# Will this change to a Trainium2 kernel pass its check?

The kernel runs 4 model parts in a row (lintf, samvit, mingru, tinystar) on the 8 cores of one Trainium2 chip. It is written with Tile and Bass and kept as a source tree under src/, which a build step joins into one file. The check builds it, runs it in the instruction-level simulator with the race detector on, and compares the outputs with a reference. The source before the change passes.

## The change

~~~diff
--- a/src/samvit/attend.py
+++ b/src/samvit/attend.py
@@ -20,7 +20,7 @@
     t, cols = p.t, p.t("s.cols")
     x = t("s.x").rearrange("p a f -> p (a f)")
     m = p.dve.tensor_copy(t("s.x"), t("l.pair")[:, bass.ds(side, 1), :])
-    spin(p, 4, 8, m)
+    spin(p, 4, 2, m)
     root = statistics(p, x, C.CHUNKS, t("stat"), t("mean"), t("root")[:, 0:1], C.EPS, m)
     xn = centred(p, t("s.xn")[:, 0:512], x, t("mean"), t("root")[:, 0:1], root)
     turned = turn(p, t("s.xn")[:, 0:512], (0, 1), (REPEATED[0:3], REPEATED[3:6]), xn)
--- a/src/schedule.py
+++ b/src/schedule.py
@@ -42,15 +42,16 @@
             core = nc.sync.partition_id()
             fill(p, core)
             consts.make(p)
+            nc.gpsimd.remote_dma_hostgen_rebase()
             k, mine = l_attend.stage(p)
             states = exchange.gather(p, "states", t("l.states"), t("l.mine").rearrange("p j f -> p (j f)"), mine)
             p.stream.through("s.own", after=states.here)
             y = l_mlp.stage(p, l_mix.stage(p, k, states))
+            warm.spin(p, 0, 10)
             rows = exchange.swap(p, "rows", t("l.pair")[:, 0, :], t("l.pair")[:, 1, :], y)
             p.stream.through("t.kn", after=rows.here)
-        with p.section("samvit_early"):
+        with p.section("samvit"):
             s_attend.prepare(p)
-        with p.section("samvit"):
             qk, v = s_attend.stage(p, side)
             m_windows.prepare(p)
             mT = s_scores.stage(p, qk, v)
@@ -80,13 +81,13 @@
             mT = t_attend.stage(p, q, *kv)
             h2 = t_mlp.project(p, mT)
             h2s = exchange.gather(p, "h2s", t("t.h2s"), t("t.h2T").rearrange("p k r -> p (k r)"), h2)
-            exchange.gather(p, "y2", p.gathered["y2"], t("m.y2"), h2)
             p.stream.hold(h2s.here)
         with tc.If(core == 0):
             outputs.by_rank(p, p.outs[0], p.gathered["y0"])
             outputs.by_fours(p, p.outs[1], p.gathered["y1"], 0, 16, 0)
         with p.section("tinystar_mlp"):
             shares = exchange.scatter(p, "shares", t("t.shares"), t("t.part"), t_mlp.stage(p, h2s), "R p (S c) -> S p R c")
+            exchange.gather(p, "y2", p.gathered["y2"], t("m.y2"), None)
             exchange.gather(p, "all", t("t.all"), t("t.y"), t_total.stage(p, shares))
         outputs.by_fours(p, p.outs[2], p.gathered["y2"], 7, 3, 0)
         outputs.by_fours(p, p.outs[2], p.gathered["y2"], 0, 7, 3)
~~~

## Review

The change shortens a spin in src/samvit/attend.py, adds a hostgen rebase and a spin in src/schedule.py, merges section samvit_early into samvit, and moves the y2 gather. What does src/schedule.py hold around these lines before the change?

~~~text
$ cat -n src/schedule.py | sed -n '1,80p'
1	from contextlib import ExitStack
2	from src.common import consts, exchange, outputs, slots, warm
3	from src.common.program import Program
4	from src.lintf import attend as l_attend
5	from src.lintf import loads as l_loads
6	from src.lintf import mix as l_mix
7	from src.lintf import mlp as l_mlp
8	from src.lintf import plan as l_plan
9	from src.mingru import loads as m_loads
10	from src.mingru import mlp as m_mlp
11	from src.mingru import plan as m_plan
12	from src.mingru import scan as m_scan
13	from src.mingru import windows as m_windows
14	from src.samvit import attend as s_attend
15	from src.samvit import loads as s_loads
16	from src.samvit import mlp as s_mlp
17	from src.samvit import plan as s_plan
18	from src.samvit import scores as s_scores
19	from src.tinystar import attend as t_attend
20	from src.tinystar import keys as t_keys
21	from src.tinystar import loads as t_loads
22	from src.tinystar import mlp as t_mlp
23	from src.tinystar import plan as t_plan
24	from src.tinystar import query as t_query
25	from src.tinystar import total as t_total
26	PLAN = [*consts.PLAN, *slots.PLAN, *l_plan.PLAN, *s_plan.PLAN, *m_plan.PLAN, *t_plan.PLAN]
27	def fill(p, core):
28	    first, second = s_loads.batches(p, core)
29	    m_own, m_late = m_loads.batches(p)
30	    vec, kn, vn, t_first, t_late = t_loads.batches(p, core)
31	    for batches in (first, [kn], second, m_own, m_late, [vec], t_first, [vn], t_late):
32	        p.stream.add(batches)
33	def run(tc, ins, outs):
34	    with ExitStack() as stack, tc.manual_schedule():
35	        p = Program(tc, ins, outs, PLAN, stack)
36	        t, nc = p.t, p.nc
37	        p.stream.add(l_loads.batches(p))
38	        side = nc.vector.snap(nc.vector.partition_id() // 4)
39	        p.gathered = slots.gathered(p)
40	        with p.section("lintf"):
41	            p.stream.through("l.up0")
42	            core = nc.sync.partition_id()
43	            fill(p, core)
44	            consts.make(p)
45	            k, mine = l_attend.stage(p)
46	            states = exchange.gather(p, "states", t("l.states"), t("l.mine").rearrange("p j f -> p (j f)"), mine)
47	            p.stream.through("s.own", after=states.here)
48	            y = l_mlp.stage(p, l_mix.stage(p, k, states))
49	            rows = exchange.swap(p, "rows", t("l.pair")[:, 0, :], t("l.pair")[:, 1, :], y)
50	            p.stream.through("t.kn", after=rows.here)
51	        with p.section("samvit_early"):
52	            s_attend.prepare(p)
53	        with p.section("samvit"):
54	            qk, v = s_attend.stage(p, side)
55	            m_windows.prepare(p)
56	            mT = s_scores.stage(p, qk, v)
57	            heads = exchange.swap(p, "heads", t("s.other"), t("s.mT").rearrange("p j r -> p (j r)"), mT)
58	            p.stream.through("m.wo", after=heads.here)
59	            s_mlp.early(p, mT)
60	            part = s_mlp.stage(p, heads)
61	            halves = exchange.scatter(p, "halves", t("s.halves"), t("s.part"), part, "R (m S j) c -> S (R m j) c", m=4, j=4)
62	            p.stream.through("m.gate", after=halves.here)
63	        with p.section("mingru"):
64	            m_scan.prepare(p)
65	            t_keys.turn(p, range(0, 12), (4, 5, 6, 7), t_keys.double(p))
66	            piece, y1 = m_windows.stage(p, None)
67	            pieces = exchange.gather(p, "pieces", t("m.pieces"), t("m.piece").rearrange("p k r -> p (k r)"), piece)
68	            p.stream.through("m.up", after=pieces.here)
69	            exchange.to_first(p, "outs", [(p.gathered["y0"], t("l.pair")[:, 1, :]), (p.gathered["y1"], t("m.y1"))], y1)
70	            warm.spin(p, 1, 9)
71	            g = m_scan.stage(p, pieces)
72	            trail = exchange.scatter(p, "trail", t("m.gT"), t("m.g"), g)
73	            p.stream.through("t.down", after=trail.here)
74	            m_mlp.early(p)
75	            warm.spin(p, 1, 6)
76	            m_mlp.stage(p, trail)
77	        with p.section("tinystar"):
78	            t_query.prepare(p)
79	            q, kv = t_query.stage(p)
80	            mT = t_attend.stage(p, q, *kv)
~~~

The file src/schedule.py showed that line 46 gathers states, line 49 swaps rows, and section samvit_early holds the single call s_attend.prepare. What does the exchange module do on each engine for gather, swap, scatter and to_first, and which semaphores does it use?

~~~text
$ cat -n src/common/exchange.py | sed -n '1,80p'
1	from concourse.libnrt import CoreAddress, get_dma_mask_from_physical, logical_to_physical_core_id
2	from concourse.replica_groups import get_cc_xor_peer_info
3	from src.common.isa import GROUP
4	from src.common.lanes import Mark
5	CORES_PER_NODE = 128
6	TO_FIRST = 4 * 16 + 4 * 8
7	class Sent:
8	    def __init__(self, here, there):
9	        self.here, self.there = here, there
10	def _semaphores(p, name):
11	    return [p.tc.alloc_semaphore(f"{name}_{end}", fresh=True) for end in ("in", "out")]
12	def _track(p, arrived, n, dst, sent, m, src):
13	    p.foreign += [(arrived, n, dst), (sent, m, src)]
14	    return Sent(Mark(sent, m), Mark(arrived, n))
15	def flat(marks):
16	    if isinstance(marks, (list, tuple)):
17	        return [m for part in marks for m in flat(part)]
18	    return [] if marks is None else [marks]
19	def _broadcast(p, name, dst, src, ready, **how):
20	    arrived, sent = _semaphores(p, name)
21	    pool, last = p.nc.gpsimd, flat(ready)
22	    p.pool.after(last[:-1])
23	    if not p.entered:
24	        how["bir_kernel_barrier"], p.entered = GROUP, True
25	    trigger = pool.remote_dma_broadcast_einops(dst, src, remote_sem=arrived, local_sem=sent, **how)
26	    if last:
27	        trigger.wait_op(last[-1].sem, last[-1].count, "sem-ge")
28	    return _track(p, arrived, trigger.ins.remote_sem_inc(), dst, sent, pool.remote_dma_broadcast_local_sem_inc, src)
29	def gather(p, name, every, mine, ready):
30	    return _broadcast(p, name, every, mine, ready, repeat="R p f -> S p R f")
31	def scatter(p, name, out, mine, ready, pattern="R p S f -> S p R f", **sizes):
32	    return _broadcast(p, name, out, mine, ready, rearrange=pattern, sizes=sizes or None)
33	def swap(p, name, theirs, mine, ready):
34	    arrived, sent = _semaphores(p, name)
35	    pool = p.nc.gpsimd
36	    for arm in pool.switch_core_id(n=CORES_PER_NODE):
37	        peer = get_cc_xor_peer_info(arm.logical, 4)
38	        pool.wait_ge(ready.sem, ready.count)
39	        pool.remote_dma(theirs, mine, remote_sem=arrived, local_sem=sent, pid=peer.peer_pid, routing_id=peer.peer_routing_id, dma_engine_mask=peer.peer_dma_mask)
40	    n = bin(peer.peer_dma_mask).count("1")
41	    return _track(p, arrived, n, theirs, sent, n, mine)
42	def to_first(p, name, pieces, ready):
43	    arrived, sent = _semaphores(p, name)
44	    pool = p.nc.gpsimd
45	    for arm in pool.switch_core_id(n=CORES_PER_NODE):
46	        rank = arm.logical % 8
47	        here, there = (logical_to_physical_core_id(k) for k in (arm.logical, arm.logical - rank))
48	        first, mask = CoreAddress.from_physical(there), get_dma_mask_from_physical(here, there)
49	        for m in flat(ready):
50	            pool.wait_ge(m.sem, m.count)
51	        for gathered, mine in pieces:
52	            pool.remote_dma(gathered[:, rank, :], mine, remote_sem=arrived, local_sem=sent, pid=first.pnc, routing_id=first.rid, dma_engine_mask=mask)
53	        own = len(pieces) * bin(mask).count("1")
54	        if rank:
55	            pool.nop().then_inc(arrived, len(pieces) * TO_FIRST)
56	        if own < len(pieces) * 16:
57	            pool.nop().then_inc(sent, len(pieces) * 16 - own)
58	    for gathered, mine in pieces:
59	        p.foreign += [(arrived, len(pieces) * TO_FIRST, gathered), (sent, len(pieces) * 16, mine)]
~~~

The section helper and the exits matter for the merge of samvit_early into samvit. What does src/common/program.py do when a section opens and closes?

~~~text
$ cat -n src/common/program.py | sed -n '1,80p'
1	from contextlib import contextmanager
2	from src.common.arena import Arena
3	from src.common.lanes import EPOCH, Lane
4	from src.common.stream import Stream
5	class Bank:
6	    def __init__(self, ap):
7	        self.ap, self.free = ap, None
8	class Program:
9	    def __init__(self, tc, ins, outs, plan, stack):
10	        self.tc, self.nc = tc, tc.nc
11	        nc = tc.nc
12	        self.ins = {k: v[tuple(slice(None) for _ in v.shape)] for k, v in ins.items()}
13	        self.outs = [v[:, :] for v in outs]
14	        engines = dict(pe=nc.tensor, act=nc.scalar, dve=nc.vector, pool=nc.gpsimd)
15	        self.lanes = {k: Lane(k, e, tc.alloc_semaphore("lane_" + k)) for k, e in engines.items()}
16	        self.pe, self.act, self.dve, self.pool = (self.lanes[k] for k in engines)
17	        self.arena = Arena(tc, plan, stack)
18	        self.pairs = self.arena.pairs
19	        self.bank = [Bank(self.pairs[i // 2][:, i % 2, :]) for i in range(8)]
20	        self.stream = Stream(self)
21	        self.entered = False
22	    def t(self, name):
23	        return self.arena.ap(name)
24	    @contextmanager
25	    def section(self, name):
26	        done = {}
27	        EPOCH[0] += 1
28	        with self.tc.tile_critical(name=name, done=done):
29	            for lane in self.lanes.values():
30	                lane.begin()
31	            for bank in self.bank:
32	                bank.free = None
33	            self.stream.begin()
34	            self.finished, self.foreign = {}, []
35	            yield
36	            self.stream.finish(done)
37	            for sem, count, ap in self.foreign:
38	                done.setdefault((sem, count), []).append(whole(ap))
39	            for lane in self.lanes.values():
40	                assert lane.covered, f"{name}: the last instructions of {lane.name} raise nothing"
41	                if lane.count:
42	                    late = [whole(a) for n, a in lane.touched.items() if n not in self.finished]
43	                    done.setdefault((lane.sem, lane.count), []).extend(late)
44	            for tensor, mark in self.finished.values():
45	                done.setdefault((mark.sem, mark.count), []).append(tensor)
46	    def finish(self, ap, mark):
47	        self.finished[ap.tensor.name] = (whole(ap), mark)
48	def whole(ap):
49	    t = ap.tensor
50	    return t[tuple(slice(None) for _ in t.shape)]
~~~

program.py lines 27 to 45 reset bank.free, lanes and stream per section. The change alters the spin of src/samvit/attend.py and the section of prepare. What do prepare, norm and stage issue there, on which banks?

~~~text
$ cat -n src/samvit/attend.py | sed -n '1,75p'
1	from concourse import bass
2	from src.common.isa import ALU, FN
3	from src.common.mm import bias_row, chain, cols_by, rows_by
4	from src.common.norm import centred, statistics
5	from src.common.turn import bf16, scaled, turn
6	from src.common.vectors import JOINED, REPEATED, SIX, columns
7	from src.common.warm import spin
8	from src.samvit import config as C
9	EVEN, ODD = 5, 6
10	Q_BANKS, K_BANKS = (2, 3, 7), (0, 1, 2)
11	def prepare(p):
12	    t = p.t
13	    p.act.engine.preload_act_table(FN.Exp)
14	    parts = [(t("s.wide"), JOINED), (t("s.wide"), SIX), (t("s.tall"), [slice(0, 128)])]
15	    p.cols_s = columns(p, t("s.cols"), parts, 7, None, p.act)
16	    p.dve.tensor_scalar(t("s.half")[:2, :], t("s.rows")[:2, :], 0.5, None, ALU.mult)
17	    for par, b in enumerate((EVEN, ODD)):
18	        chain(p, p.bank[b].ap[:, 0:384], [(t("flip"), t("s.hank")[:, par::2, :])], part="first")
19	def norm(p, side):
20	    t, cols = p.t, p.t("s.cols")
21	    x = t("s.x").rearrange("p a f -> p (a f)")
22	    m = p.dve.tensor_copy(t("s.x"), t("l.pair")[:, bass.ds(side, 1), :])
23	    spin(p, 4, 8, m)
24	    root = statistics(p, x, C.CHUNKS, t("stat"), t("mean"), t("root")[:, 0:1], C.EPS, m)
25	    xn = centred(p, t("s.xn")[:, 0:512], x, t("mean"), t("root")[:, 0:1], root)
26	    turned = turn(p, t("s.xn")[:, 0:512], (0, 1), (REPEATED[0:3], REPEATED[3:6]), xn)
27	    marks = []
28	    for lane, bank in ((p.dve, 0), (p.act, 1)):
29	        for n in range(3):
30	            i = 3 * bank + n
31	            m = scaled(p, lane, t("s.hT")[:, i, :], bf16(p.bank[bank])[:, n * 128 : n * 128 + 128],
32	                       C.column(cols, C.TILES_A, i, C.GAIN_A), C.column(cols, C.TILES_A, i, C.BIAS_A), [turned[bank], p.cols_s])
33	        p.bank[bank].free = m
34	        marks.append(m)
35	    return marks
36	def project(p, hT):
37	    t, cols = p.t, p.t("s.cols")
38	    vb = p.bank[4]
39	    for j in range(3):
40	        s = slice(j * 128, j * 128 + 128)
41	        qb, kb = p.bank[Q_BANKS[j]], p.bank[K_BANKS[j]]
42	        q = chain(p, qb.ap[:, 0:128], cols_by(t("s.hT"), t("s.wq"), s), [hT, qb.free])
43	        q = p.dve.after(q).tensor_scalar(t("s.qT")[:, j, :], qb.ap[:, 0:128], cols[:, C.BIAS_Q + j : C.BIAS_Q + j + 1], C.SCALE, ALU.add, ALU.mult)
44	        k = chain(p, kb.ap[:, 0:128], cols_by(t("s.hT"), t("s.wk"), s), kb.free)
45	        k = p.act.after(k).activation(t("s.kT")[:, j, :], kb.ap[:, 0:128], FN.Identity, bias=cols[:, C.BIAS_K + j : C.BIAS_K + j + 1])
46	        qb.free, kb.free = q, k
47	    v = chain(p, vb.ap[:, 0:384], rows_by(t("s.hT"), t("s.wv"), slice(0, 384)) + [bias_row(p, t("s.rows"), C.ROW_V, slice(0, 384), 128)])
48	    v = p.dve.after(v).tensor_copy(t("s.v"), vb.ap[:, 0:384].rearrange("p (h f) -> p h f", h=6))
49	    vb.free = v
50	    return [q, k], v
51	def stage(p, side):
52	    return project(p, norm(p, side))
~~~

The diff adds a hostgen rebase on gpsimd, which src/common/exchange.py does not show. Where do the libraries define it and call it?

~~~text
$ grep -rnE 'hostgen_rebase|hostgen' lib/concourse
(library or docs, not printed)
~~~

The last part of src/schedule.py decides where the y2 gather stood and who reads gathered y2. What follows line 80?

~~~text
$ cat -n src/schedule.py | sed -n '77,110p'
77	        with p.section("tinystar"):
78	            t_query.prepare(p)
79	            q, kv = t_query.stage(p)
80	            mT = t_attend.stage(p, q, *kv)
81	            h2 = t_mlp.project(p, mT)
82	            h2s = exchange.gather(p, "h2s", t("t.h2s"), t("t.h2T").rearrange("p k r -> p (k r)"), h2)
83	            exchange.gather(p, "y2", p.gathered["y2"], t("m.y2"), h2)
84	            p.stream.hold(h2s.here)
85	        with tc.If(core == 0):
86	            outputs.by_rank(p, p.outs[0], p.gathered["y0"])
87	            outputs.by_fours(p, p.outs[1], p.gathered["y1"], 0, 16, 0)
88	        with p.section("tinystar_mlp"):
89	            shares = exchange.scatter(p, "shares", t("t.shares"), t("t.part"), t_mlp.stage(p, h2s), "R p (S c) -> S p R c")
90	            exchange.gather(p, "all", t("t.all"), t("t.y"), t_total.stage(p, shares))
91	        outputs.by_fours(p, p.outs[2], p.gathered["y2"], 7, 3, 0)
92	        outputs.by_fours(p, p.outs[2], p.gathered["y2"], 0, 7, 3)
93	        nc.scalar.dma_start(out=p.outs[3], in_=t("t.all").rearrange("p s c -> p (s c)"))
~~~

schedule.py lines 77 and 83 show that the y2 gather stood in tinystar. Hazards: (a) the rebase may be illegal or clash, (b) s.half and cols_s marks may lose a section wait, (c) m.y2 is sent without a mark. For hazard (c): where is m.y2 placed, written and read, and which lines name gathered tiles and t.y, t.all, t.part, t.shares?

~~~text
$ grep -rnE 'm\.y2|"y2"|gathered|t\.part|t\.shares|"t\.y|t\.all' src
src/tinystar/query.py:30:    x = t("m.y2")[:B, :]
src/tinystar/total.py:4:    m = p.dve.after(shares.there).tensor_reduce(t("t.sum"), t("t.shares").rearrange("p r c -> p c r"), X, ALU.add)
src/tinystar/total.py:5:    return p.dve.after(m).tensor_copy(t("t.y"), t("t.sum"))
src/tinystar/mlp.py:30:        marks.append(p.dve.after(m).tensor_copy(t("t.part")[:, C.COLS[c]], out) if c == 0 else p.act.after(m).copy(t("t.part")[:, C.COLS[c]], out))
src/tinystar/plan.py:51:        ("t.part", (96, 768), BF16),
src/tinystar/plan.py:52:        ("t.y", (96, 96), BF16),
src/tinystar/residual.py:10:        steps = [(t("ident")[:B, :B], t("m.y2")[:B, C.CHUNKS[c]]), bias_row(p, t("t.rows"), C.ROW_O, C.COLS[c], B)]
src/schedule.py:39:        p.gathered = slots.gathered(p)
src/schedule.py:69:            exchange.to_first(p, "outs", [(p.gathered["y0"], t("l.pair")[:, 1, :]), (p.gathered["y1"], t("m.y1"))], y1)
src/schedule.py:83:            exchange.gather(p, "y2", p.gathered["y2"], t("m.y2"), h2)
src/schedule.py:86:            outputs.by_rank(p, p.outs[0], p.gathered["y0"])
src/schedule.py:87:            outputs.by_fours(p, p.outs[1], p.gathered["y1"], 0, 16, 0)
src/schedule.py:89:            shares = exchange.scatter(p, "shares", t("t.shares"), t("t.part"), t_mlp.stage(p, h2s), "R p (S c) -> S p R c")
src/schedule.py:90:            exchange.gather(p, "all", t("t.all"), t("t.y"), t_total.stage(p, shares))
src/schedule.py:91:        outputs.by_fours(p, p.outs[2], p.gathered["y2"], 7, 3, 0)
src/schedule.py:92:        outputs.by_fours(p, p.outs[2], p.gathered["y2"], 0, 7, 3)
src/schedule.py:93:        nc.scalar.dma_start(out=p.outs[3], in_=t("t.all").rearrange("p s c -> p (s c)"))
src/common/slots.py:11:    ("t.shares", (96, 8, 96), BF16),
src/common/slots.py:12:    ("t.all", (96, 8, 96), BF16),
src/common/slots.py:14:OUTPUTS = {"y0": (128, 8, 512), "y1": (64, 8, 768), "y2": (40, 8, 512)}
src/common/slots.py:15:def gathered(p):
src/common/slots.py:16:    return {n: p.nc.dram_tensor("gathered_" + n, list(s), BF16)[:, :, :] for n, s in OUTPUTS.items()}
src/common/outputs.py:1:def by_rank(p, out, gathered):
src/common/outputs.py:2:    p.nc.sync.dma_start(out=out.rearrange("(r p) f -> p r f", p=128), in_=gathered)
src/common/outputs.py:3:def by_fours(p, out, gathered, first, count, at):
src/common/outputs.py:5:    mine = gathered.rearrange("(m j) r f -> m j r f", j=4)
src/common/exchange.py:51:        for gathered, mine in pieces:
src/common/exchange.py:52:            pool.remote_dma(gathered[:, rank, :], mine, remote_sem=arrived, local_sem=sent, pid=first.pnc, routing_id=first.rid, dma_engine_mask=mask)
src/common/exchange.py:58:    for gathered, mine in pieces:
src/common/exchange.py:59:        p.foreign += [(arrived, len(pieces) * TO_FIRST, gathered), (sent, len(pieces) * 16, mine)]
src/mingru/mlp.py:37:    return p.dve.after(m).tensor_copy(t("m.y2"), residual(p))
src/mingru/plan.py:45:        ("m.y2", (40, 512), BF16),
~~~

The grep showed src/mingru/mlp.py line 37 writes m.y2 and src/mingru/plan.py line 45 places it. Up to which stage does the plan keep m.y2, and at which offset?

~~~text
$ cat -n src/mingru/plan.py | sed -n '1,60p'
1	from src.common.arena import pack
2	from src.common.isa import BF16, F32
3	FIRST, A, G, M, T = "l_attend", "m_scan", "m_gates", "m_mlp", "t_attend"
4	PLAN = [
5	    *pack("const", 8608, (FIRST, M), [
6	        ("m.vec", (2, 128), BF16),
7	        ("m.cols", (128, 3), F32),
8	        ("m.rows", (1, 512), BF16),
9	        ("m.ga", (64, 512), BF16),
10	        ("m.gm", (40, 512), BF16),
11	        ("m.fold", (128, 64), BF16),
12	        ("m.order", (64, 40), BF16),
13	    ]),
14	    *pack("w3", 0, (FIRST, M), [
15	        ("m.wy", (128, 4, 128), BF16),
16	        ("m.wu", (128, 4, 128), BF16),
17	        ("m.wf", (128, 4, 128), BF16),
18	        ("m.wo", (128, 8, 512), BF16),
19	    ]),
20	    *pack("w1", 0, ("s_attend", M), [
21	        ("m.gate", (128, 4, 1536), BF16),
22	        ("m.up", (128, 4, 1536), BF16),
23	        ("m.down", (128, 12, 512), BF16),
24	    ]),
25	    *pack("act", 0, (A, T), [("m.y1", (64, 768), BF16)]),
26	    *pack("act", 2048, (A, M), [
27	        ("m.total", (64, 2), F32),
28	        ("m.junk", (64, 512), BF16),
29	        ("m.xn", (64, 512), BF16),
30	        ("m.piece", (128, 4, 48), BF16),
31	    ]),
32	    *pack("act", 5120, (A, M), [
33	        ("m.th", (128, 320), F32),
34	        ("m.keep", (128, 320), F32),
35	        ("m.feed", (128, 320), F32),
36	        ("m.trail", (128, 320), F32),
37	        ("m.side", (128, 320), F32),
38	        ("m.g", (128, 8, 40), BF16),
39	    ]),
40	    *pack("act", 12288, (A, T), [
41	        ("m.xn2", (40, 512), BF16),
42	        ("m.h2T", (128, 4, 40), BF16),
43	        ("m.sg", (128, 12, 40), F32),
44	        ("m.hid", (128, 12, 40), BF16),
45	        ("m.y2", (40, 512), BF16),
46	    ]),
47	]
~~~

Hazard (c) needs the other side: which tinystar tiles share bytes with m.y2, and in which stages?

~~~text
$ cat -n src/tinystar/plan.py | sed -n '1,75p'
1	from src.common.arena import pack
2	from src.common.isa import BF16, F32
3	FIRST, A, M, S = "l_attend", "t_attend", "t_mlp", "t_sum"
4	PLAN = [
5	    *pack("const", 12192, (FIRST, S), [
6	        ("t.wide", (4, 768), BF16),
7	        ("t.tall", (9, 128), BF16),
8	        ("t.cols", (128, 58), F32),
9	        ("t.rows", (4, 768), BF16),
10	        ("t.eighth", (2, 768), BF16),
11	        ("t.pick", (12, 96), F32),
12	        ("t.sel", (12, 96), BF16),
13	        ("t.swap", (128, 128), BF16),
14	    ]),
15	    *pack("w4", 0, (FIRST, A), [
16	        ("t.kn", (128, 12, 6, 64), BF16),
17	        ("t.vn", (128, 12, 6, 64), BF16),
18	        ("t.kT", (128, 12, 3, 128), BF16),
19	    ]),
20	    *pack("w1", 36864, ("s_attend", A), [
21	        ("t.wq", (128, 6, 768), BF16),
22	        ("t.wk", (128, 6, 2, 64), BF16),
23	        ("t.wv", (128, 6, 64), BF16),
24	    ]),
25	    *pack("w2", 20480, ("m_scan", S), [
26	        ("t.wo", (128, 6, 768), BF16),
27	        ("t.up", (128, 6, 384), BF16),
28	        ("t.down", (128, 3, 768), BF16),
29	    ]),
30	    *pack("act", 2048, (A, S), [
31	        ("t.xn", (12, 768), BF16),
32	        ("t.hT", (128, 6, 12), BF16),
33	        ("t.hf", (128, 6, 12), F32),
34	        ("t.qT", (128, 6, 12), BF16),
35	        ("t.qq", (128, 12, 32), BF16),
36	        ("t.vnew", (12, 64), BF16),
37	        ("t.top", (128, 3), F32),
38	        ("t.tot", (128, 3, 2), F32),
39	        ("t.inv", (128, 3), F32),
40	        ("t.mix", (128, 3, 64), BF16),
41	        ("t.mT", (128, 6, 12), BF16),
42	        ("t.h2T", (128, 6, 12), BF16),
43	        ("t.x1", (12, 768), BF16),
44	        ("t.hid", (128, 3, 96), BF16),
45	    ]),
46	    *pack("w2", 0, (A, S), [
47	        ("t.pr", (128, 3, 2, 384), BF16),
48	        ("t.prT", (128, 3, 6, 128), BF16),
49	    ]),
50	    *pack("w2", 9216, (M, S), [
51	        ("t.part", (96, 768), BF16),
52	        ("t.y", (96, 96), BF16),
53	        ("t.sum", (96, 96), F32),
54	    ]),
55	]
~~~

m.y2 lies in act at 12288 + 1024 + 320 + 1920 + 960 = 16512 to 17536, while the tinystar act pack starts at 2048 and holds small tiles. Hazard (a): the search pointed to lib/concourse/tile.py line 659. What do the lines around it ask for before the next reset?

~~~text
$ cat -n lib/concourse/tile.py | sed -n '635,700p'
(library or docs, not printed)
~~~

tile.py lines 655 to 666, on sends that count their completion on a local_sem= slot, ask for an executed wait for everything sent on that slot before the next reset. Whether other tiles in act or recv lie over m.y2 is open. Which regions and stages do the slots of src/common/slots.py use?

~~~text
$ cat -n src/common/slots.py | sed -n '1,20p'
1	from src.common.arena import pack
2	from src.common.isa import BF16
3	PLAN = pack("recv", 0, ("l_attend", "t_sum"), [
4	    ("l.states", (128, 8, 260), BF16),
5	    ("l.pair", (128, 2, 512), BF16),
6	    ("s.other", (128, 384), BF16),
7	    ("s.halves", (128, 768), BF16),
8	    ("m.pieces", (128, 8, 192), BF16),
9	    ("m.gT", (128, 8, 40), BF16),
10	    ("t.h2s", (128, 8, 72), BF16),
11	    ("t.shares", (96, 8, 96), BF16),
12	    ("t.all", (96, 8, 96), BF16),
13	])
14	OUTPUTS = {"y0": (128, 8, 512), "y1": (64, 8, 768), "y2": (40, 8, 512)}
15	def gathered(p):
16	    return {n: p.nc.dram_tensor("gathered_" + n, list(s), BF16)[:, :, :] for n, s in OUTPUTS.items()}
~~~

slots.py uses recv and DRAM, so m.y2 in act stays untouched by those. Left is s.half of hazard (b): what does the PE wait for before the chain in src/samvit/mlp.py reads it?

~~~text
$ cat -n src/samvit/mlp.py | sed -n '10,54p'
10	def halves(p, pair):
11	    return [p.pairs[pair][:, 0, :], p.pairs[pair][:, 1, 0:256]]
12	def early(p, mT):
13	    t, x = p.t, p.t("s.x").rearrange("p a f -> p (a f)")
14	    for c, out in enumerate(halves(p, RESIDUAL)):
15	        cols = C.COLS[c]
16	        steps = [(t("ident"), x[:, C.CHUNKS[c]]), bias_row(p, t("s.rows"), C.ROW_O, cols, 128)]
17	        steps += [(t("s.mT")[:, k, :], t("s.own")[:, k, cols], mT) for k in range(3)]
18	        chain(p, out, steps, [p.bank[2].free, p.bank[3].free], part="first")
19	def projected(p, heads):
20	    t = p.t
21	    other = t("s.other").rearrange("p (k r) -> p k r", k=3)
22	    for c, out in enumerate(halves(p, RESIDUAL)):
23	        x1 = chain(p, out, [(other[:, k, :], t("s.far")[:, k, C.COLS[c]]) for k in range(3)], [heads.there, p.stream.mark("s.far")], part="next")
24	    return x1
25	def norm(p, x1):
26	    t, cols = p.t, p.t("s.cols")
27	    row = p.pairs[RESIDUAL][:, :, :].rearrange("p a f -> p (a f)")[:, 0:768]
28	    root = statistics(p, row, C.COLS, t("stat"), t("mean"), t("root")[:, 0:1], C.EPS, x1)
29	    xn = centred_halves(p, t("s.xn"), p.pairs[RESIDUAL][:, :, :], t("mean"), t("root")[:, 0:1], t("root")[:, 1:2], root)
30	    turned = turn(p, t("s.xn"), (0, 6), (SIX[0:3], SIX[3:6]), xn)
31	    marks = []
32	    for lane, bank, m0, first in ((p.dve, 0, turned[0], 0), (p.act, 6, turned[1], 3)):
33	        for n in range(3):
34	            k = first + n
35	            m = scaled(p, lane, t("s.h2T")[:, k, :], bf16(p.bank[bank])[:, n * 128 : n * 128 + 128],
36	                       C.column(cols, C.TILES_M, k, C.GAIN_M), C.column(cols, C.TILES_M, k, C.BIAS_M), m0)
37	        p.bank[bank].free = m
38	        marks.append(m)
39	    xh = p.act.after(xn).activation(t("s.xh"), row, FN.Copy, scale=0.5)
40	    return marks, xh
41	def stage(p, heads):
42	    t = p.t
43	    p.act.engine.preload_act_table(FN.Gelu_apprx_tanh)
44	    x1 = projected(p, heads)
45	    spin(p, 4, 6)
46	    h2, xh = norm(p, x1)
47	    hid = up_gelu(p, t("s.hid"), t("s.h2T"), t("s.up"), t("s.cols"), C.BIAS_UP, (0, 1, 6, 7), h2, [p.stream.mark("s.up0", "s.up1", "s.up2")] * 3)
48	    for c, out in enumerate(halves(p, PARTIAL)):
49	        steps = [bias_row(p, t("s.half"), C.ROW_DOWN, C.COLS[c], 128)]
50	        steps += [(t("s.hid")[:, j, :], t("s.down")[:, j, C.COLS[c]], hid[j], p.stream.mark(f"s.down{j // 6}")) for j in range(12)]
51	        m = chain(p, out, steps, p.bank[4 + c].free)
52	        m = p.dve.after(m, xh).tensor_tensor(t("s.part")[:, C.COLS[c]], out, t("s.xh")[:, C.COLS[c]], ALU.add)
53	    return m
~~~

The chain at samvit/mlp.py line 51 reads s.half, named at line 49. Well before it, the chain at attend.py line 42 is handed hT, the marks of norm, and those of the vector engine among them come after its s.half write (attend.py lines 16 and 28 to 35). Left open are what a second reset compiles to and how Tile places section waits. Does the changed kernel pass the check?

## Verdict

1. The change shortens a samvit spin, which keeps its mark m on bank 4, adds a bank 0 spin and a ring reset in lintf, merges samvit_early into samvit, and sends y2 in tinystar_mlp without a mark.
2. Merge: s.half lost the section boundary, but the chain at attend.py line 42 is handed hT, which holds later marks of the vector engine (attend.py lines 28 to 35), before samvit/mlp.py line 49. s.cols has p.cols_s at attend.py line 32, now of the same epoch.
3. y2: m.y2 sits in act at 16512 to 17536, span to t_attend. The tinystar act tiles start at 2048 and sum to about 6 KB, and the other tinystar_mlp tiles are in w2, recv and const. The writer (mingru/mlp.py line 37) precedes the section; Tile's entry wait is likely. Its completion is tracked before lines 91 and 92 by exchange.py line 13.
4. Reset: it precedes the first send, the gather of states, so no send is open (tile.py lines 655 to 666). How the compiler treats it beside its own reset was not read: open, the heaviest risk, likely harmless.

Forecast: passes.

## The check

~~~text
tile_stack_lintf_samvit_mingru_tinystar.py: 45 modules, 1478 lines
Relative error of output 0 in the simulator: 2.730e-03
Relative error of output 1 in the simulator: 4.127e-03
Relative error of output 2 in the simulator: 5.113e-03
Relative error of output 3 in the simulator: 6.109e-03
1 passed
~~~

## What the pass rests on

The changed kernel passed with relative errors up to 6.109e-03, which does not say why. The merge makes p.cols_s a mark of the same epoch at attend.py line 32. Do statistics and centred wait for the scalar engine anyway, which would order the s.cols copy?

~~~text
$ cat -n src/common/norm.py | sed -n '1,30p'
1	from src.common.isa import ALU, FN
2	def statistics(p, x, chunks, stat, mean, root, eps, ready):
3	    dve, rows = p.dve, x.shape[0]
4	    for i, c in enumerate(chunks):
5	        m = dve.after(ready).bn_stats(stat[:rows, i, :], x[:, c])
6	    m = dve.after(m).bn_aggr(mean[:rows, :], stat[:rows, : len(chunks), :])
7	    m = dve.after(m).tensor_scalar(root[:rows, :], mean[:rows, 1:2], eps, None, ALU.add)
8	    return p.pool.after(m).tensor_tensor(root[:rows, :], root[:rows, :], p.t("half")[:rows, :], ALU.pow)
9	def centred(p, out, x, mean, root, mark):
10	    rows = x.shape[0]
11	    return p.dve.after(mark).tensor_scalar(out, x, mean[:rows, 0:1], root[:rows, :], ALU.subtract, ALU.mult)
12	def centred_halves(p, out, pair, mean, root, shift, mark):
13	    rows = out.shape[0]
14	    low = p.dve.after(mark).tensor_scalar(out[:, 0:512], pair[:, 0, :], mean[:rows, 0:1], root[:rows, :], ALU.subtract, ALU.mult)
15	    m = p.pool.after(mark).tensor_tensor(shift[:rows, :], mean[:rows, 0:1], root[:rows, :], ALU.mult)
16	    m = p.pool.after(m).tensor_scalar(shift[:rows, :], shift[:rows, :], -1.0, None, ALU.mult)
17	    high = p.act.after(m).activation(out[:, 512:768], pair[:, 1, 0:256], FN.Identity, bias=shift[:rows, :], scale=root[:rows, :])
18	    return [low, high]
19	def mean_square(p, x, junk, total, root, eps, ready):
20	    rows, n = x.shape[0], x.shape[1]
21	    m = p.act.after(ready).activation(junk, x, FN.Square, accum_out=total[:rows, :])
22	    m = p.dve.after(m).tensor_scalar(root[:rows, :], total[:rows, :], 1.0 / n, eps, ALU.mult, ALU.add)
23	    return p.pool.after(m).tensor_tensor(root[:rows, :], root[:rows, :], p.t("half")[:rows, :], ALU.pow)
~~~

The other path: do turn and scaled in src/common/turn.py wait for anything of the scalar engine besides the mark passed in?

~~~text
$ cat -n src/common/turn.py | sed -n '1,30p'
1	from src.common.isa import ALU, BF16, FN
2	def bf16(bank, rows=128):
3	    return bank.ap.bitcast(BF16)[:rows, :]
4	def turn(p, src, banks, tiles, ready):
5	    rows, marks = src.shape[0], []
6	    ident = p.t("ident")[:rows, :rows]
7	    for b, ks in zip(banks, tiles):
8	        dst = bf16(p.bank[b])
9	        for n, s in enumerate(ks):
10	            last = n == len(ks) - 1
11	            lane = p.pe.after(ready, p.bank[b].free)
12	            m = (lane if last else lane.quiet).transpose(dst[:, n * rows : (n + 1) * rows], src[:, s], ident)
13	        marks.append(m)
14	    return marks
15	def scaled(p, lane, out, src, gain, bias, mark):
16	    if lane is p.dve:
17	        if bias is None:
18	            return lane.after(mark).tensor_scalar(out, src, gain, None, ALU.mult)
19	        return lane.after(mark).tensor_scalar(out, src, gain, bias, ALU.mult, ALU.add)
20	    return lane.after(mark).activation(out, src, FN.Identity, bias=0.0 if bias is None else bias, scale=gain)
~~~

norm.py lines 3 to 11 use the vector engine and the pool, and turn.py line 11 waits on the passed mark and bank.free; neither path takes a scalar-engine mark. Does dropping p.cols_s at src/samvit/attend.py line 32 leave the s.cols reads unordered?

The merge puts the scalar engine's copy into s.cols (vectors.py line 32) and the vector engine's scaled reads (attend.py line 31) in one section, with no section boundary between. The mark p.cols_s is now of the current epoch and makes the vector engine wait for that copy. The paths through statistics, centred and turn carry marks of the vector engine, the pool and the PE. Without p.cols_s the vector engine should read gains and biases that nothing orders after the copy.

~~~diff
--- a/src/samvit/attend.py
+++ b/src/samvit/attend.py
@@ -29,7 +29,7 @@
         for n in range(3):
             i = 3 * bank + n
             m = scaled(p, lane, t("s.hT")[:, i, :], bf16(p.bank[bank])[:, n * 128 : n * 128 + 128],
-                       C.column(cols, C.TILES_A, i, C.GAIN_A), C.column(cols, C.TILES_A, i, C.BIAS_A), [turned[bank], p.cols_s])
+                       C.column(cols, C.TILES_A, i, C.GAIN_A), C.column(cols, C.TILES_A, i, C.BIAS_A), [turned[bank]])
         p.bank[bank].free = m
         marks.append(m)
     return marks
~~~

Likely a data race: the build should pass, and the race detector should raise RaceCondition on s.cols between the scalar engine's copy and the vector engine's first scaled read in samvit norm.

~~~text
tile_stack_lintf_samvit_mingru_tinystar.py: 45 modules, 1478 lines
E   concourse.bass_interp.WorkerRaceCondition: Worker process crashed during simulation: 2 (exit code 1), 3 (exit code 1)
E   Worker 2 raised bass_rust.RaceCondition: Single-core race (core 1)
E   READ(timed_kernel/s.cols_990) without proper synchronization with prior op WRITE(timed_kernel/s.cols_990) which is Activation instruction #41, but this READ is only synchronized with Activation instructions through #40.
E   Prior Instruction I-1005 : ACT TensorCopy wait:S[lane_pe]>=29 out=[dt.float32@timed_kernel/s.cols_990_set:[[66, 128], [1, 66]]] in=[dt.bfloat16@pair3_set+1024:[[2048, 128], [1, 66]]]  update:S[lane_act]++1 layer=timed_kernel
E   Current Instruction I-1036 : DVE TensorScalarPtr wait:S[lane_pe]>=34 out=[dt.bfloat16@timed_kernel/s.hT_1034_set:[[768, 128], [1, 128]]] in=[dt.bfloat16@pair0_set:[[2048, 128], [1, 128]], dt.float32@timed_kernel/s.cols_990_set:[[66, 128], [1, 1]], dt.float32@timed_kernel/s.cols_990_set+1:[[66, 128], [1, 1]]] op0=AluOpType.mult reverse0=False op1=AluOpType.add reverse1=False apply_transpose=False is_tensor_scalar_addr=False is_scalar_tensor_tensor=False is_tensor_tensor_scan=False negate_second_output=False  update:S[lane_dve]++1 layer=timed_kernel
E   Prior WRITE AP: PhysicalAccessPattern(ap=[[66, 128], [1, 66]], offset=0, dtype=dt.float32, dynamic_ap_info=None, memref='timed_kernel/s.cols_990', memsetref='timed_kernel/s.cols_990_set', shape_register=None, bass_ap=None)
E   Current READ AP: PhysicalAccessPattern(ap=[[66, 128], [1, 1]], offset=0, dtype=dt.float32, dynamic_ap_info=None, memref='timed_kernel/s.cols_990', memsetref='timed_kernel/s.cols_990_set', shape_register=None, bass_ap=None)
E   Shadow view of prior WRITE:416
E   Shadow view of current READ:435
E   Prior Instruction Traceback:
E     File "test_sim_stack_lintf_samvit_mingru_tinystar.py", line 1161, in test_tile_stack_lintf_samvit_mingru_tinystar
E       _rtest()
E     File "test_sim_stack_lintf_samvit_mingru_tinystar.py", line 867, in test_tile_stack_lintf_samvit_mingru_tinystar
E       _ret = tile_stack_lintf_samvit_mingru_tinystar_kernel(tc, ins, outs)
E     File "src/main.py:16, in tile_stack_lintf_samvit_mingru_tinystar_kernel
E       schedule__run(tc, ins, outs)
E     File "src/schedule.py:54, in schedule__run
E       samvit_attend__prepare(p)
E     File "src/samvit/attend.py:15, in samvit_attend__prepare
E       p.cols_s = common_vectors__columns(p, t("s.cols"), parts, 7, None, p.act)
E     File "src/common/vectors.py:32, in common_vectors__columns
E       out = lane.after(m).copy(cols[:, 0:at], src) if lane is p.act else lane.after(m).tensor_copy(cols[:, 0:at], src)
E     File "src/common/lanes.py:38, in <lambda>
E       return lambda *args, **how: self.issue(op, True, args, how)
E     File "src/common/lanes.py:30, in issue
E       inst = getattr(self.engine, op)(*args, **how)
E   Current Instruction Traceback:
E     File "test_sim_stack_lintf_samvit_mingru_tinystar.py", line 1161, in test_tile_stack_lintf_samvit_mingru_tinystar
E       _rtest()
E     File "test_sim_stack_lintf_samvit_mingru_tinystar.py", line 867, in test_tile_stack_lintf_samvit_mingru_tinystar
E       _ret = tile_stack_lintf_samvit_mingru_tinystar_kernel(tc, ins, outs)
E     File "src/main.py:16, in tile_stack_lintf_samvit_mingru_tinystar_kernel
E       schedule__run(tc, ins, outs)
E     File "src/schedule.py:55, in schedule__run
E       qk, v = samvit_attend__stage(p, side)
E     File "src/samvit/attend.py:52, in samvit_attend__stage
E       return samvit_attend__project(p, samvit_attend__norm(p, side))
E     File "src/samvit/attend.py:31, in samvit_attend__norm
E       m = common_turn__scaled(p, lane, t("s.hT")[:, i, :], common_turn__bf16(p.bank[bank])[:, n * 128 : n * 128 + 128],
E     File "src/common/turn.py:19, in common_turn__scaled
...
E     File "src/common/lanes.py:30, in issue
E       inst = getattr(self.engine, op)(*args, **how)
E   caused by RuntimeError: in instruction I-1036: OpDebugInfo(OpDebugInfoData { op_name: None, tensorizer_id: None, filename: Some("tile_stack_lintf_samvit_mingru_tinystar.py"), lineno: Some(94), bass_funcname: Some("common_lanes__Lane.issue"), kernel_name: Some("test_tile_stack_lintf_samvit_mingru_tinystar:timed_kernel"), 
E   (The other workers' errors are in this exception's `raised`, and on stderr.)
1 failed
~~~

## Why

In the changed kernel, prepare and stage of src/samvit/attend.py share one section, and program.py line 27 raises the epoch once per section, so p.cols_s is a mark of the current epoch. At attend.py line 32 it orders the vector engine's scaled reads of s.cols after the scalar engine's copy (vectors.py line 32), which raises lane_act. The run without it ended in RaceCondition: the read was synchronized with Activation instructions only through #40, and the write was #41. That run isolates this mark alone; the ring reset, both spins and the moved y2 send were not tested separately. Where the copy into s.cols and these reads had a section boundary between them, or the mark p.cols_s of the same section, the kernel passed; in one section without that mark, it raced.

Read before the verdict: src/schedule.py:1-80, src/common/exchange.py:1-80, src/common/program.py:1-80, src/samvit/attend.py:1-75, src/schedule.py:77-110, src/mingru/plan.py:1-60, src/tinystar/plan.py:1-75, lib/concourse/tile.py:635-700, src/common/slots.py:1-20, src/samvit/mlp.py:10-54.
